# Will this change to a Trainium2 kernel pass its check?

The kernel runs 4 model parts in a row (lintf, samvit, mingru, tinystar) on the 8 cores of one Trainium2 chip. It is written with Tile and Bass and kept as a source tree under src/, which a build step joins into one file. The check builds it, runs it in the instruction-level simulator with the race detector on, and compares the outputs with a reference. The source before the change passes.

## The change

~~~diff
--- a/src/common/kit.py
+++ b/src/common/kit.py
@@ -10,6 +10,6 @@
         self.tc, self.nc, self.ins, self.outs = tc, tc.nc, ins, outs
         nc = tc.nc
         self.pe, self.act, self.dve, self.pool, self.sp = nc.tensor, nc.scalar, nc.vector, nc.gpsimd, nc.sync
-        self.t, self.banks, self.w, self.slot_of = {}, [], {}, {}
+        self.t, self.banks, self.w, self.slot_of, self.filler = {}, [], {}, {}, None
         self.sems = {name: tc.alloc_semaphore(f"lane_{name}") for name in ("pe", "act", "dve", "pool", "vectors", "vectors_pool")}
 
--- a/src/common/mm.py
+++ b/src/common/mm.py
@@ -6,10 +6,24 @@
             pe.wait(*marks[0])
         inst = pe.engine.matmul(out, lhsT, rhs, start=i == 0, stop=i == len(mms) - 1)
     return pe.count(inst, last)
+class Filler:
+    def __init__(self, chains):
+        self.todo = [(mm, i == 0, i == len(c) - 1) for c in map(list, chains) for i, mm in enumerate(c)]
+        self.marks = []
+    def put(self, s, n):
+        some = bool(self.todo)
+        for (out, lhsT, rhs), first, last in self.todo[:n]:
+            inst = s.pe.engine.matmul(out, lhsT, rhs, start=first, stop=last)
+            if last:
+                self.marks.append(s.pe.count(inst))
+        del self.todo[:n]
+        return some
 def idle(k, s, n, b, after=()):
     s.pe.wait(*after)
     ones, out = k.t["ones"], k.banks[b]
-    for i in range(n):
+    while n and k.filler and k.filler.put(s, 4):
+        n -= 1
+    for _ in range(n):
         inst = s.pe.engine.matmul(out[:, :], ones[:], ones[:, 0:1].broadcast_to([128, 512]), start=True, stop=True)
     if n:
         s.pe.count(inst, [out])
--- a/src/lintf/plan.py
+++ b/src/lintf/plan.py
@@ -31,7 +31,7 @@
 ]
 TP, COLS, K, V, STATE, Q, TOTAL = (0, 1, 4, 5), 7, 2, 3, (4, 5), 6, 7
 REST = {
-    1: dict(den=0, num=1, out=2, norm=(3, 4), ring=(5, 6, 7), rows=0),
+    1: dict(den=0, num=1, out=2, norm=(3, 4), ring=(7, 5, 6), rows=0),
     0: dict(den=0, num=1, out=2, norm=(3, 0), ring=(1, 2, 3), rows=0),
 }
 
--- a/src/samvit/bias.py
+++ b/src/samvit/bias.py
@@ -29,12 +29,17 @@
     for i in range(PAIRS):
         s.dve.tensor_scalar(sel[:, i, :], select[:], k.t["sam_bpair"][:, i : i + 1], None, OP.mult)
     s.holds(row, win, select, sel, k.t["sam_bpair"])
-def build(k, s):
-    win, sel, pb = k.t["sam_bwin"], k.t["sam_bsels"], k.t["sam_pb"]
-    for g, copy in enumerate((s.act.copy, s.dve.tensor_copy)):
-        out = bank(k, plan.BIAS[g], [P, 3, P])
-        mms = [(out[:, i, :], sel[:, 3 * g + i, PAD - 8 * a : PAD - 8 * a + P], win[:, :, PAD - 8 * a : PAD - 8 * a + 64]) for i in range(3) for a in range(SHIFTS)]
-        m = mm.chain(s.pe, mms)
-        copy(pb[:, 3 * g : 3 * g + 3, :], out, after=[m], last=[k.banks[plan.BIAS[g]]])
-    s.holds(win, sel, pb)
+def filler(k):
+    win, sel = k.t["sam_bwin"], k.t["sam_bsels"]
+    window = lambda a: win[:, :, PAD - 8 * a : PAD - 8 * a + 64]
+    placed = lambda j, a: sel[:, j, PAD - 8 * a : PAD - 8 * a + P]
+    outs = [bank(k, b, [P, 3, P]) for b in plan.BIAS]
+    return mm.Filler([[(outs[g][:, i, :], placed(3 * g + i, a), window(a)) for i in range(3) for a in range(SHIFTS)] for g in range(2)])
+def collect(k, s):
+    k.filler.put(s, len(k.filler.todo))
+    for g, m in enumerate(k.filler.marks):
+        b = plan.BIAS[g]
+        s.dve.tensor_copy(k.t["sam_pb"][:, 3 * g : 3 * g + 3, :], bank(k, b, [P, 3, P]), after=[m], last=[k.banks[b]])
+    s.holds(k.t["sam_bwin"], k.t["sam_bsels"], k.t["sam_pb"])
+    k.filler = None
 
--- a/src/samvit/plan.py
+++ b/src/samvit/plan.py
@@ -35,7 +35,7 @@
     ("odd", "sam_rows", [64, 768], BF, "sam_q"),
     ("odd", "lin_rows0", [64, 512], BF, "sam_pt"),
 ]
-BIAS = (0, 2)
+BIAS = (5, 6)
 NORM_A, K, V, Q = (4, 5), 6, (7, 4), 5
 S, PT, DEN, MIX = (6, 7), (4, 5), 0, 1
 OUT, NORM_M = 2, (3, 0)
--- a/src/schedule.py
+++ b/src/schedule.py
@@ -55,15 +55,15 @@
         query.run(k, s)
     with section(k, "sam_bias_in") as s:
         sam_bias.prepare(k, s)
-    with section(k, "sam_bias") as s:
-        sam_bias.build(k, s)
     vectors.load(k, "samvit", k.pool)
     vectors.load(k, "mingru", k.pool)
     with section(k, "cols_lintf") as s:
         vectors.columns(k, s, "lintf", 2)
+    k.filler = sam_bias.filler(k)
     with section(k, "lin_attend1") as s:
         x2 = lin_second.output(k, s, 1, mix.mixed(k, s, 1, mix.state(k, s)))
         ready = lin_second.normed(k, s, 1, *x2)
+        sam_bias.collect(k, s)
         tables.use(k, "gelu")
         ring = Ring(*lin_plan.REST[1]["ring"])
         lin_second.down(k, s, ring, 1, x2[0], lin_second.up(k, s, ring, ready))
~~~

## Review

The diff turns the bias products into filler that mm.idle issues on banks 5 and 6, with collection later in lin_attend1. Where in src/ are idle, Ring, the banks, sam_pb, sam_bsels and sam_bwin used, and in which files does the code that shares them lie?

~~~text
$ grep -rnE 'idle\(|Ring\(|ring\.|sam_pb|sam_bsels|sam_bwin|REST|plan\.BIAS|def bank' src
src/tinystar/keys.py:32:    ring = Ring(*plan.TURN)
src/tinystar/keys.py:34:        b, credit = ring.take()
src/tinystar/keys.py:40:        ring.free(b, copy(tt[:, c], ps[:, MAIN]))
src/tinystar/second.py:19:    ring = Ring(*plan.MLP)
src/tinystar/second.py:24:        ring.free(b, next(copies)(dst, out.rearrange("p m (r c) -> p m r c", c=N), after=[m], last=[k.banks[b]]))
src/samvit/bias.py:33:    win, sel, pb = k.t["sam_bwin"], k.t["sam_bsels"], k.t["sam_pb"]
src/samvit/bias.py:35:        out = bank(k, plan.BIAS[g], [P, 3, P])
src/samvit/bias.py:38:        copy(pb[:, 3 * g : 3 * g + 3, :], out, after=[m], last=[k.banks[plan.BIAS[g]]])
src/samvit/plan.py:3:    ("odd", "sam_pb", [P, 6, P], BF),
src/samvit/plan.py:12:    ("odd", "sam_bsels", [96, 6, 184], BF, "sam_p"),
src/samvit/plan.py:18:    ("odd", "sam_bwin", [96, 2, 120], BF, "sam_mix"),
src/samvit/second.py:20:    ring = Ring(*plan.MLP)
src/samvit/second.py:25:        ring.free(b, s.dve.tensor_tensor(own[:, at, :], out[:, :, 0:N], x2[:, at, :], OP.add, after=[sent], last=[k.banks[b]]))
src/schedule.py:68:        ring = Ring(*lin_plan.REST[1]["ring"])
src/schedule.py:84:        ring = Ring(*lin_plan.REST[0]["ring"])
src/schedule.py:88:        rows.to_rows(k, s, k.t["lin_y0"], k.t["lin_rows0"][:], lin_plan.REST[0]["rows"], [m])
src/schedule.py:99:        rows.to_rows(k, s, k.t["lin_y1"], k.t["lin_rows1"][:], lin_plan.REST[1]["rows"])
src/common/mm.py:9:def idle(k, s, n, b, after=()):
src/common/norm.py:26:        mm.idle(k, s, idle[0], banks[1])
src/common/norm.py:31:    mm.idle(k, s, idle[1], idle[2])
src/common/arena.py:48:def bank(k, i, shape, dtype=F32, base=0):
src/common/gelu.py:7:        ms, (b, credit) = range(lo, min(lo + per, hts)), ring.take()
src/common/gelu.py:13:        out += [ring.free(b, m)] * len(ms)
src/common/gelu.py:18:        ms, (b, credit) = range(lo, lo + per), ring.take()
src/setup.py:17:        mm.idle(k, s, 18, 0, [consts.make(k, s)])
src/lintf/mix.py:16:    b = plan.REST[half]
src/lintf/mix.py:24:    mm.idle(k, s, 3 * half, b["out"])
src/lintf/query.py:15:    mm.idle(k, s, 3, plan.REST[1]["num"])
src/lintf/norm_in.py:16:    mm.idle(k, s, 2, plan.TP[0], [m])
src/lintf/norm_in.py:23:    mm.idle(k, s, 3, plan.K)
src/lintf/plan.py:33:REST = {
src/lintf/second.py:6:    b = plan.REST[half]
src/lintf/second.py:11:    mm.idle(k, s, half, b["norm"][0])
src/lintf/second.py:16:    b, x2, x2b = plan.REST[half], k.t["lin_x2"], k.t["lin_x2b"]
src/lintf/second.py:31:        m = ring.free(b, s.dve.tensor_tensor(y[:], out, k.t["lin_x2"][:], OP.add, after=[m, xf], last=[k.banks[b]]))
~~~

The list showed idle in mix.py:24, lintf/second.py:11, norm.py:26 and 31, Ring in schedule.py:68, and tiles sam_bsels over sam_p and sam_bwin over sam_mix. What does schedule.py, named by the diff, run before, in and after lin_attend1, and does any section between use sam_pb?

~~~text
$ cat -n src/schedule.py | sed -n '26,104p'
26	from src.tinystar import queries
27	from src.tinystar import second as tin_second
28	SLOTS = 16
29	FLAT = "p a b -> p (a b)"
30	ORDER = [*range(16), 0, 6, 7, 8, 9, 10, 11, 12, 13, 1, 2]
31	PLANS = (consts.PLAN, vectors.PLAN, lin_plan.TENSORS, sam_plan.TENSORS, min_plan.TENSORS, tin_plan.TENSORS)
32	def run(tc, ins, outs):
33	    with ExitStack() as es:
34	        k = Kit(tc, ins, outs)
35	        es.enter_context(arena.placed(k, PLANS, SLOTS, min_plan.APART))
36	        k.gathers = outputs.gathers(k)
37	        es.enter_context(exchange.opened(k, k.gathers))
38	        es.enter_context(tc.manual_schedule())
39	        groups = [*lin_loads.loads(ins), *sam_loads.loads(ins), *min_loads.loads(ins), *tin_loads.loads(ins)]
40	        groups[16:16] = [tin_loads.past(ins, "k"), tin_loads.past(ins, "v")]
41	        take = Stream(k, groups, ORDER).take
42	        setup.first(k, take)
43	        take(2)
44	        setup.zeros(k)
45	        lintf(k, take)
46	        samvit(k, take)
47	        mingru(k, take)
48	        tinystar(k, take)
49	def lintf(k, take):
50	    with section(k, "lin_in") as s:
51	        state.run(k, s, norm_in.run(k, s, norm_in.stats(k, s)))
52	    exchange.all_gather(k, "state", k.t["lin_parts"][:], k.t["lin_part"][:].rearrange(FLAT), "R p c -> S p R c")
53	    take(7, sent="lin_part")
54	    with section(k, "lin_q") as s:
55	        query.run(k, s)
56	    with section(k, "sam_bias_in") as s:
57	        sam_bias.prepare(k, s)
58	    with section(k, "sam_bias") as s:
59	        sam_bias.build(k, s)
60	    vectors.load(k, "samvit", k.pool)
61	    vectors.load(k, "mingru", k.pool)
62	    with section(k, "cols_lintf") as s:
63	        vectors.columns(k, s, "lintf", 2)
64	    with section(k, "lin_attend1") as s:
65	        x2 = lin_second.output(k, s, 1, mix.mixed(k, s, 1, mix.state(k, s)))
66	        ready = lin_second.normed(k, s, 1, *x2)
67	        tables.use(k, "gelu")
68	        ring = Ring(*lin_plan.REST[1]["ring"])
69	        lin_second.down(k, s, ring, 1, x2[0], lin_second.up(k, s, ring, ready))
70	    tables.use(k, "ln_exp")
71	    with section(k, "cols_samvit") as s:
72	        vectors.columns(k, s, "samvit", 3)
73	def first_half_mixed(k):
74	    with section(k, "lin_mixed0") as s:
75	        mix.mixed(k, s, 0)
76	def first_half_output(k):
77	    with section(k, "lin_output0") as s:
78	        lin_second.output(k, s, 0, None)
79	def first_half_norm(k):
80	    with section(k, "lin_norm0") as s:
81	        lin_second.normed(k, s, 0, None, None)
82	def first_half_mlp(k):
83	    with section(k, "lin_mlp0") as s:
84	        ring = Ring(*lin_plan.REST[0]["ring"])
85	        marks = lin_second.up(k, s, ring)
86	        tables.use(k, "ln_exp")
87	        m = lin_second.down(k, s, ring, 0, None, marks)
88	        rows.to_rows(k, s, k.t["lin_y0"], k.t["lin_rows0"][:], lin_plan.REST[0]["rows"], [m])
89	        s.holds(k.t["lin_rows0"])
90	def samvit(k, take):
91	    with section(k, "sam_norm") as s:
92	        project_in.normed(k, s)
93	    with section(k, "sam_kv") as s:
94	        project_in.keys_values(k, s)
95	    exchange.pair_swap(k, "kv", [(k.t["sam_k"][:, 1], k.t["sam_k"][:, 0]), (k.t["sam_v"][64:128, :], k.t["sam_v"][0:64, :])])
96	    take(4)
97	    with section(k, "sam_q") as s:
98	        project_in.queries(k, s)
99	        rows.to_rows(k, s, k.t["lin_y1"], k.t["lin_rows1"][:], lin_plan.REST[1]["rows"])
100	        s.holds(k.t["lin_rows1"], k.t["lin_y1"])
101	    outputs.send(k, "y0", 1)
102	    vectors.load(k, "tinystar", k.pool)
103	    first_half_mixed(k)
104	    with section(k, "sam_attention") as s:
~~~

schedule.py:64-69 showed mix.state, mixed, output, normed, then Ring(7, 5, 6) after the change, with up and down; no call in lines 60-72 names sam_pb. Following Ring from schedule.py:68 and the gelu.py hits: how does common/ring.py read in full?

~~~text
$ grep -rnE . src/common/ring.py
1:class Ring:
2:    def __init__(self, *banks):
3:        self.banks, self.at, self.credit = banks, 0, {}
4:    def take(self):
5:        b = self.banks[self.at % len(self.banks)]
6:        self.at += 1
7:        return b, self.credit.get(b, ())
8:    def free(self, b, mark):
9:        self.credit[b] = [mark]
10:        return mark
~~~

The Ring hit at schedule.py:68 feeds lin_second.up and down, and gelu.py:7 takes ring banks. What does lintf/second.py do with banks, norms and the ring in output, normed, up and down?

~~~text
$ cat -n src/lintf/second.py | sed -n '1,40p'
1	from src.common import gelu, mm, norm, project
2	from src.common.kit import OP, P
3	from src.lintf import plan
4	from src.lintf.config import EPS, HT, KT, N, WIDTH
5	def output(k, s, half, mixed):
6	    b = plan.REST[half]
7	    x, mix, x2, x2b = k.t["lin_x"], k.t["lin_mix"], k.t["lin_x2"], k.t["lin_x2b"]
8	    residual = lambda m: (x[:, m * P : (m + 1) * P], k.t["ident"][:, half * N : half * N + N])
9	    w = mm.column_blocks([k.w["lin_wo"]], KT)
10	    out, m = project.project(k, s, b["out"], w, lambda kt: mix[:, kt, :], KT, KT, N, "lintf_b_o", residual, ready=lambda kt: [mixed])
11	    mm.idle(k, s, half, b["norm"][0])
12	    xb, xf = project.split_sum(k, s, "lin", out, b["out"], [m])
13	    s.holds(x, mix, x2, x2b, k.t["ident"], k.t["vec_lintf"], k.slot_of["lin_wo"])
14	    return xf, xb
15	def normed(k, s, half, xf, xb):
16	    b, x2, x2b = plan.REST[half], k.t["lin_x2"], k.t["lin_x2b"]
17	    idle = (3 * half, 4 * half, b["ring"][0])
18	    ready = norm.feature_norm(k, s, "lin", x2[:], x2b[:], k.t["lin_hn"], range(KT), WIDTH, EPS, "lintf_g_m", "lintf_b_m", b["norm"], (xf, xb), idle)
19	    s.holds(x2, x2b, *(k.t["lin_" + n] for n in ("sq", "c", "t", "rstd", "hn")), k.t["ones"], k.t[EPS], k.t["cols_lintf"])
20	    return ready
21	def up(k, s, ring, ready=(None,) * KT):
22	    h, hid = k.t["lin_hn"], k.t["lin_hid"]
23	    w = mm.column_blocks([k.w["lin_up0"], k.w["lin_up1"]], 8)
24	    marks = gelu.up(k, s, ring, lambda kt: h[:, kt, :], ready, w, KT, HT, N, "lintf_b_mup", hid)
25	    s.holds(h, hid, k.t["ident"], k.t["vec_lintf"], k.slot_of["lin_up0"], k.slot_of["lin_up1"])
26	    return marks
27	def down(k, s, ring, half, xf=None, ready=(None,) * HT):
28	    hid, y = k.t["lin_hid"], k.t[f"lin_y{half}"]
29	    w = mm.row_blocks([k.w["lin_down0"], k.w["lin_down1"]], 8)
30	    for _, b, out, m in gelu.down(k, s, ring, hid, ready, w, HT, KT, N, "lintf_b_mdown"):
31	        m = ring.free(b, s.dve.tensor_tensor(y[:], out, k.t["lin_x2"][:], OP.add, after=[m, xf], last=[k.banks[b]]))
32	    s.holds(hid, y, k.t["lin_x2"], k.t["ident"], k.t["vec_lintf"], k.slot_of["lin_down0"], k.slot_of["lin_down1"])
33	    return m
~~~

ring.py:4-7 showed that take returns credit.get(b, ()), so banks 5 and 6 of the fresh Ring carry no credit at first take although collect reads them; second.py:17 passes ring[0], now bank 7, to idle. Following gelu.up and gelu.down from second.py:24 and 30: what does the first matmul on each ring bank wait for?

~~~text
$ cat -n src/common/gelu.py | sed -n '1,40p'
1	from src.common import mm, vectors
2	from src.common.arena import bank
3	from src.common.kit import ACT, P
4	def up(k, s, ring, h, ready, w, kts, hts, n, bias, hid):
5	    per, out = 512 // n, []
6	    for lo in range(0, hts, per):
7	        ms, (b, credit) = range(lo, min(lo + per, hts)), ring.take()
8	        hp = bank(k, b, [P, len(ms), n])
9	        mms = [vectors.bias_mm(k, hp[:, m - lo, :], bias, m, n) for m in ms]
10	        mms += mm.features(lambda m: hp[:, m - lo, :], w, h, range(kts), ms, lambda kt: [ready[kt]])
11	        m = mm.chain(s.pe, mms, after=credit)
12	        m = s.act.activation(hid[:, lo : lo + len(ms), :], hp, ACT.Gelu_apprx_tanh, after=[m], last=[k.banks[b]])
13	        out += [ring.free(b, m)] * len(ms)
14	    return out
15	def down(k, s, ring, hid, ready, w, hts, mts, n, bias=None, bias_n=None, parts=1):
16	    per = mts // parts
17	    for lo in range(0, mts, per):
18	        ms, (b, credit) = range(lo, lo + per), ring.take()
19	        out = bank(k, b, [P, per, n])
20	        mms = list(mm.features(lambda m: out[:, m - lo, :], w, lambda kt: hid[:, kt, :], range(hts), ms, lambda kt: [ready[kt]]))
21	        nb = bias_n or n
22	        mms += [vectors.bias_mm(k, out[:, m - lo, 0:nb], bias, m, nb) for m in ms] if bias else []
23	        yield lo, b, out, mm.chain(s.pe, mms, after=credit)
~~~

gelu.py:9-13 showed bias_mm first on each bank that gelu.up takes, with only credit as its wait and the ready marks on the feature products; collect copies on s.dve after normed. Following s.pe.wait, count and last=[bank] to the Kit of the diff: does common/kit.py hold wait, count, last or section?

~~~text
$ cat -n src/common/kit.py | sed -n '1,80p'
1	from concourse import mybir
2	BF = mybir.dt.bfloat16
3	F32 = mybir.dt.float32
4	ACT = mybir.ActivationFunctionType
5	OP = mybir.AluOpType
6	X = mybir.AxisListType.X
7	P = 128
8	class Kit:
9	    def __init__(self, tc, ins, outs):
10	        self.tc, self.nc, self.ins, self.outs = tc, tc.nc, ins, outs
11	        nc = tc.nc
12	        self.pe, self.act, self.dve, self.pool, self.sp = nc.tensor, nc.scalar, nc.vector, nc.gpsimd, nc.sync
13	        self.t, self.banks, self.w, self.slot_of = {}, [], {}, {}
14	        self.sems = {name: tc.alloc_semaphore(f"lane_{name}") for name in ("pe", "act", "dve", "pool", "vectors", "vectors_pool")}
~~~

kit.py:8-14 showed engines, containers and semaphores, but no wait or last. sems on line 14 are the lead: which file of src/ defines wait, count and holds, and what do their lines contain?

~~~text
$ grep -rnE 'def (wait|count|holds|section|chain|bias_mm|features|feature_norm|__getattr__|__enter__|__exit__|use)\b|last=\(|add_dep|sem_wait|wait_ge|then_inc|^(HT|KT|N|WIDTH)\b|HT, |manual_' src
src/tinystar/config.py:1:N = 12
src/tinystar/config.py:3:WIDTH = 768
src/tinystar/config.py:4:KT = 6
src/tinystar/config.py:7:HT = 3
src/tinystar/second.py:6:from src.tinystar.config import EPS, FOLD, FROM, HT, KT, N, WIDTH
src/tinystar/second.py:20:    marks = gelu.up(k, s, ring, lambda kt: hh[:, :, kt, :], [None] * KT, up, KT, HT, 8 * N, "tinystar_b_up", hid)
src/tinystar/second.py:22:    for lo, b, out, m in gelu.down(k, s, ring, hid, marks, down, HT, KT, 8 * N, parts=2):
src/samvit/config.py:1:N = 64
src/samvit/config.py:2:WIDTH = 768
src/samvit/config.py:3:KT = 6
src/samvit/config.py:5:HT = 12
src/samvit/second.py:5:from src.samvit.config import EPS, FOLD, HT, KT, N, WIDTH
src/samvit/second.py:21:    marks = gelu.up(k, s, ring, lambda kt: hh[:, :, kt, :], [None] * KT, up, KT, HT, 2 * N, "samvit_b_up", hid)
src/samvit/second.py:22:    for lo, b, out, m in gelu.down(k, s, ring, hid, marks, down, HT, KT, 2 * N, "samvit_b_down", bias_n=N, parts=2):
src/schedule.py:38:        es.enter_context(tc.manual_schedule())
src/common/mm.py:1:def chain(pe, mms, after=(), last=()):
src/common/mm.py:17:def transposes(pe, pairs, ident, after=(), last=()):
src/common/mm.py:22:def features(out, w, x, kts, mts, ready=None):
src/common/norm.py:6:def inverse_root(k, s, out, var, scale, eps, after, last=()):
src/common/norm.py:9:def reciprocal(k, s, out, in_, eps, after, last=()):
src/common/norm.py:16:def feature_norm(k, s, tag, x, xb, h, kts, width, eps, gain, shift, banks, after, idle=(0, 0, 0)):
src/common/section.py:7:    def wait(self, *marks):
src/common/section.py:10:                self.engine.wait_ge(lane.sem, n)
src/common/section.py:12:    def count(self, inst, last=()):
src/common/section.py:13:        inst.then_inc(self.sem, 1)
src/common/section.py:18:    def __getattr__(self, name):
src/common/section.py:20:        def counted(*args, after=(), last=(), **kw):
src/common/section.py:29:    def holds(self, *tensors):
src/common/section.py:36:def section(k, name):
src/common/stream.py:34:                    queue.dma_start(out=select(view), in_=src).then_inc(sem, 16)
src/common/stream.py:45:            k.sp.nop().then_inc(self.gates, 1)
src/common/tables.py:2:def use(k, name):
src/common/vectors.py:25:                queue.dma_start(out=dst, in_=src).then_inc(sem, 16)
src/common/vectors.py:34:def bias_mm(k, out, name, chunk, n):
src/mingru/config.py:3:N = 40
src/mingru/config.py:5:WIDTH = 512
src/mingru/config.py:6:KT = 4
src/mingru/config.py:8:HT = 12
src/mingru/second.py:5:from src.mingru.config import CT, EPS, HT, KT, N, WIDTH
src/mingru/second.py:18:    outs, marks = [bank(k, b, [P, HT, N]) for b in (plan.GATE, plan.UP)], []
(47 lines in all)
~~~

The list put wait, count, holds and section in src/common/section.py:7-36, but did not print HT, KT and N for lintf. Reading that file from line 1: what do last and holds emit, does wait keep a per-engine record of marks, and does anything order PE behind DVE beyond explicit marks?

~~~text
$ cat -n src/common/section.py | sed -n '1,60p'
1	from contextlib import contextmanager
2	NAMES = ("pe", "act", "dve", "pool")
3	class Lane:
4	    def __init__(self, name, engine, sem, done):
5	        self.engine, self.sem, self.done, self.n, self.passed = engine, sem, done, 0, {}
6	        self.serial = name == "pool"
7	    def wait(self, *marks):
8	        for lane, n in filter(None, marks):
9	            if self.passed.get(id(lane), 0) < n:
10	                self.engine.wait_ge(lane.sem, n)
11	                self.passed[id(lane)] = n
12	    def count(self, inst, last=()):
13	        inst.then_inc(self.sem, 1)
14	        self.n += 1
15	        if last:
16	            self.done.setdefault((self.sem, self.n), []).extend(t[:] for t in last)
17	        return self, self.n
18	    def __getattr__(self, name):
19	        call = getattr(self.engine, name)
20	        def counted(*args, after=(), last=(), **kw):
21	            self.wait(*after, (self, self.n) if self.serial else None)
22	            return self.count(call(*args, **kw), last)
23	        return counted
24	class Section:
25	    def __init__(self, k):
26	        self.done, self.held = {}, []
27	        self.lanes = [Lane(n, getattr(k, n), k.sems[n], self.done) for n in NAMES]
28	        self.pe, self.act, self.dve, self.pool = self.lanes
29	    def holds(self, *tensors):
30	        self.held += [t[:] for t in tensors]
31	    def close(self):
32	        for lane in self.lanes:
33	            if lane.n:
34	                self.done.setdefault((lane.sem, lane.n), []).extend(self.held)
35	@contextmanager
36	def section(k, name):
37	    s = Section(k)
38	    with k.tc.tile_critical(name=name, done=s.done):
39	        yield s
40	        s.close()
~~~

section.py:7-30 showed that wait emits wait_ge for the given marks and count records last only in done; holds also adds to held, so inside a section explicit marks order PE behind DVE. second.py:18 leads to norm.feature_norm: which lane makes the ready marks, are they earlier than collect on DVE, and which banks and idles does it use?

~~~text
$ cat -n src/common/norm.py | sed -n '1,60p'
1	from src.common import mm, vectors
2	from src.common.arena import bank
3	from src.common.kit import ACT, OP, P
4	def spread(ap, n, m):
5	    return ap.unsqueeze(1).broadcast_to([P, n, m])
6	def inverse_root(k, s, out, var, scale, eps, after, last=()):
7	    m = s.act.activation(out, var, ACT.Ln, bias=k.t[eps][:], scale=scale, after=after, last=last)
8	    return s.act.activation(out, out, ACT.Exp, scale=-0.5, after=[m])
9	def reciprocal(k, s, out, in_, eps, after, last=()):
10	    m = s.act.activation(out, in_, ACT.Ln, bias=k.t[eps][:] if eps else 0.0, after=after, last=last)
11	    return s.act.activation(out, out, ACT.Exp, scale=-1.0, after=[m])
12	def affine(s, who, out, in_, g, b, after):
13	    if who == "act":
14	        return s.act.activation(out, in_, ACT.Identity, bias=b, scale=g, after=after)
15	    return s.dve.tensor_scalar(out, in_, g, b, OP.mult, OP.add, after=after)
16	def feature_norm(k, s, tag, x, xb, h, kts, width, eps, gain, shift, banks, after, idle=(0, 0, 0)):
17	    _, nd, n = x.shape
18	    nk = len(kts)
19	    sq, t, rstd = k.t[f"{tag}_sq"], k.t[f"{tag}_t"], k.t[f"{tag}_rstd"]
20	    src, m = x, after[0]
21	    if shift is not None:
22	        tot = bank(k, banks[0], [P, n])
23	        m = mm.chain(s.pe, ((tot, k.t["ones"][:], xb[:, kt, :]) for kt in kts), after=[after[1]])
24	        src = k.t[f"{tag}_c"][:]
25	        m = s.dve.scalar_tensor_tensor(src, spread(tot, nd, n), -1.0 / width, x, OP.mult, OP.add, after=[m, after[0]], last=[k.banks[banks[0]]])
26	        mm.idle(k, s, idle[0], banks[1])
27	    centred = m
28	    m = s.act.activation(sq[:], src, ACT.Square, after=[m])
29	    var = bank(k, banks[1], [P, n])
30	    m = mm.chain(s.pe, ((var, k.t["ones"][:], sq[:, kt, :]) for kt in kts), after=[m], last=[sq])
31	    mm.idle(k, s, idle[1], idle[2])
32	    for lo, hi in ((0, nd), (nd, nk)):
33	        if hi > lo:
34	            g = s.dve.tensor_tensor(t[:, lo:hi, :], src[:, kts[lo] : kts[lo] + hi - lo, :], vectors.spread(k, gain, lo, hi, n), OP.mult, after=[centred])
35	    m = inverse_root(k, s, rstd[:], var, 1.0 / width, eps, [m], last=[k.banks[banks[1]]])
36	    out = h if shift is None else t
37	    m = s.dve.tensor_tensor(out[:, 0:nk, :], t[:, 0:nk, :], spread(rstd[:], nk, n), OP.mult, after=[m, g])
38	    if shift is not None:
39	        m = s.dve.tensor_tensor(h[:, 0:nk, :], t[:, 0:nk, :], vectors.spread(k, shift, 0, nk, n), OP.add, after=[m])
40	    return [m] * nk
~~~

norm.py:39-40 showed every ready mark is the DVE shift addition, issued before collect's copies; idles sit at lines 26 and 31. From gelu.py:9-11: what does mm.chain wait for through after and each product's marks, and does the tuple of vectors.bias_mm carry any mark?

~~~text
$ grep -rnE 'def (chain|bias_mm|features|idle|bank)|marks|wait\(|count\(|return \(?(k|out|bank|pe|[a-z]+, )|start=|yield |for i, ' src/common
src/common/mm.py:1:def chain(pe, mms, after=(), last=()):
src/common/mm.py:3:    pe.wait(*after)
src/common/mm.py:4:    for i, (out, lhsT, rhs, *marks) in enumerate(mms):
src/common/mm.py:5:        if marks:
src/common/mm.py:6:            pe.wait(*marks[0])
src/common/mm.py:7:        inst = pe.engine.matmul(out, lhsT, rhs, start=i == 0, stop=i == len(mms) - 1)
src/common/mm.py:8:    return pe.count(inst, last)
src/common/mm.py:9:def idle(k, s, n, b, after=()):
src/common/mm.py:10:    s.pe.wait(*after)
src/common/mm.py:13:        inst = s.pe.engine.matmul(out[:, :], ones[:], ones[:, 0:1].broadcast_to([128, 512]), start=True, stop=True)
src/common/mm.py:15:        s.pe.count(inst, [out])
src/common/mm.py:18:    pe.wait(*after)
src/common/mm.py:21:    return pe.count(inst, last)
src/common/mm.py:22:def features(out, w, x, kts, mts, ready=None):
src/common/mm.py:24:        for i, m in enumerate(mts):
src/common/mm.py:25:            yield (out(m), w(kt, m), x(kt), ready(kt)) if ready and i == 0 else (out(m), w(kt, m), x(kt))
src/common/rank0.py:13:            chips[arm.logical // CORES] = chips.get(arm.logical // CORES, 0) + peer(arm).peer_dma_mask.bit_count()
src/common/section.py:7:    def wait(self, *marks):
src/common/section.py:8:        for lane, n in filter(None, marks):
src/common/section.py:12:    def count(self, inst, last=()):
src/common/section.py:17:        return self, self.n
src/common/section.py:21:            self.wait(*after, (self, self.n) if self.serial else None)
src/common/section.py:22:            return self.count(call(*args, **kw), last)
src/common/section.py:39:        yield s
src/common/arena.py:48:def bank(k, i, shape, dtype=F32, base=0):
src/common/stream.py:19:    pieces = [(lambda v, i=i: v[:, :, i, :], w[:, :].rearrange("(k p) n -> p k n", p=P)) for i, w in enumerate(ws)]
src/common/stream.py:20:    return pieces, (kk // P, len(ws), n)
src/common/project.py:9:    return out, mm.chain(s.pe, mms + (product + rest if late else rest + product))
src/common/project.py:12:    return m, s.dve.tensor_copy(k.t[f"{tag}_x2"][:], out, after=[m], last=[k.banks[b]])
src/common/vectors.py:14:PLACE = {name: (layer, sum(n for _, n in rows[:i])) for layer, rows in ROWS.items() for i, (name, _) in enumerate(rows)}
src/common/vectors.py:30:    return k.t[f"cols_{layer}"][:, at + chunk : at + chunk + 1]
src/common/vectors.py:33:    return k.t[f"cols_{layer}"][:, at + lo : at + hi].unsqueeze(2).broadcast_to([P, hi - lo, n])
src/common/vectors.py:34:def bias_mm(k, out, name, chunk, n):
src/common/vectors.py:36:    return out, k.t[f"vec_{layer}"][:], k.t["ident"][:, at + chunk : at + chunk + 1].broadcast_to([P, n])
src/common/vectors.py:39:    return out, k.t["ident"][:, at + chunk : at + chunk + 1].broadcast_to([P, m]), k.t[f"vec_{layer}"][:]
src/common/gelu.py:14:    return out
src/common/gelu.py:23:        yield lo, b, out, mm.chain(s.pe, mms, after=credit)
src/common/ring.py:7:        return b, self.credit.get(b, ())
~~~

mm.py:3-7 waits for after and for a fourth element; vectors.py:36 returns three elements, so bias_mm carries no mark and no credit holds bank 5 back from collect's copy. Following mix.py:16-24 from the idle list: do mix.state or mixed touch banks 5 or 6 while filler products lie there?

~~~text
$ cat -n src/lintf/mix.py | sed -n '1,40p'
1	from src.common import mm, norm
2	from src.common.arena import bank
3	from src.common.kit import OP, P
4	from src.lintf import plan
5	from src.lintf.config import DEN_EPS, KT, N
6	def state(k, s):
7	    parts, sbd = k.t["lin_parts"], k.t["lin_sbd"]
8	    tot = bank(k, plan.TOTAL, [P, KT, 65])
9	    m = mm.chain(s.pe, ((tot.rearrange("p a b -> p (a b)"), k.t["ident"][:], parts[:, r, :]) for r in range(8)))
10	    ksum = s.dve.tensor_copy(k.t["lin_ksum"][:], tot[:, :, 64:65], after=[m])
11	    top = s.act.copy(sbd[0:64, :, 0:64], tot[0:64, :, 0:64], after=[ksum])
12	    low = s.dve.tensor_copy(sbd[64:128, :, 64:128], tot[64:128, :, 0:64])
13	    s.holds(parts, sbd, k.t["lin_ksum"], k.t["ident"], k.banks[plan.TOTAL])
14	    return ksum, top, low
15	def mixed(k, s, half, state=(None, None, None)):
16	    b = plan.REST[half]
17	    q, qk, r, mix = k.t["lin_q"], k.t["lin_qk"], k.t["lin_r"], k.t["lin_mix"]
18	    cols = slice(half * N, half * N + N)
19	    m = s.dve.tensor_tensor(qk[:], q[:, :, cols], k.t["lin_ksum"][:].broadcast_to([P, KT, N]), OP.mult, after=[state[0]])
20	    den, num = bank(k, b["den"], [P, KT * N]), bank(k, b["num"], [P, KT, N])
21	    m = mm.chain(s.pe, [(den, k.t["ones_bd"][:], qk[:].rearrange("p a b -> p (a b)"))], after=[m])
22	    n = mm.chain(s.pe, ((num[:, i, :], k.t["lin_sbd"][:, i, :], q[:, i, cols]) for i in range(KT)), after=state[1:])
23	    flat = r[:].rearrange("p a b -> p (a b)")
24	    mm.idle(k, s, 3 * half, b["out"])
25	    m = norm.reciprocal(k, s, flat, den, DEN_EPS, [m], last=[k.banks[b["den"]]])
26	    m = s.dve.tensor_tensor(mix[:], num, r[:], OP.mult, after=[m, n], last=[k.banks[b["num"]]])
27	    s.holds(q, qk, r, mix, k.t["lin_sbd"], k.t["lin_ksum"], k.t["ones_bd"], k.t[DEN_EPS])
28	    return m
~~~

mix.py:8 uses plan.TOTAL, 7 by the diff's context, and line 20 den and num, 0 and 1; neither line touches 5 or 6, though the idle on line 24 can now issue filler on bank 5; den waits for the first read of bank 7 through line 19, and num (line 22) for the other two. Left open: the bytes of sam_bsels and sam_bwin during lin_attend1. Which tensors lie in odd, and over what?

~~~text
$ grep -rnE '\("odd"|^    \("even", "lin_(hid|hn|x2|c|t|sq|y1)"|lintf/config|^(HT|N|SHIFTS|APART) =|^N, |HT =' src
src/tinystar/config.py:1:N = 12
src/tinystar/config.py:7:HT = 3
src/tinystar/plan.py:9:    ("odd", "tin_a_sq", [P, 4, 12], BF),
src/tinystar/plan.py:10:    ("odd", "tin_a_c", [P, 4, 12], F32),
src/tinystar/plan.py:11:    ("odd", "tin_a_t", [P, 6, 12], F32),
src/tinystar/plan.py:12:    ("odd", "tin_a_rstd", [P, 12], F32),
src/tinystar/plan.py:13:    ("odd", "tin_h", [P, 6, 12], BF),
src/tinystar/plan.py:14:    ("odd", "tin_qs", [P, 6, 12], BF),
src/tinystar/plan.py:15:    ("odd", "tin_m1", [P, 144], F32),
src/tinystar/plan.py:16:    ("odd", "tin_m2", [P, 144], F32),
src/tinystar/plan.py:17:    ("odd", "tin_m3", [P, 144], BF),
src/tinystar/plan.py:18:    ("odd", "tin_m", [72, 2], F32),
src/tinystar/plan.py:19:    ("odd", "tin_d", [72, 2, 72], BF),
src/tinystar/plan.py:20:    ("odd", "tin_p", [P, 7, 144], BF),
src/tinystar/plan.py:21:    ("odd", "tin_rinv", [P, 144], F32),
src/tinystar/plan.py:22:    ("odd", "tin_mix", [P, 6, 12], BF),
src/tinystar/plan.py:23:    ("odd", "tin_tmp", [P, 6, 6], BF),
src/tinystar/plan.py:24:    ("odd", "tin_x2", [P, 6, 12], F32),
src/tinystar/plan.py:25:    ("odd", "tin_x2b", [P, 6, 12], BF),
src/tinystar/plan.py:26:    ("odd", "tin_sq", [P, 6, 12], BF),
src/tinystar/plan.py:27:    ("odd", "tin_c", [P, 6, 12], F32),
src/tinystar/plan.py:28:    ("odd", "tin_t", [P, 6, 12], F32),
src/tinystar/plan.py:29:    ("odd", "tin_rstd", [P, 12], F32),
src/tinystar/plan.py:30:    ("odd", "tin_hn", [P, 6, 12], BF),
src/tinystar/plan.py:32:    ("odd", "tin_hid", [P, 3, 96], BF),
src/tinystar/plan.py:33:    ("odd", "tin_part", [P, 8, 72], BF),
src/tinystar/plan.py:35:    ("odd", "tin_y", [P, 6, 12], BF),
src/samvit/config.py:1:N = 64
src/samvit/config.py:5:HT = 12
src/samvit/plan.py:3:    ("odd", "sam_pb", [P, 6, P], BF),
src/samvit/plan.py:4:    ("odd", "sam_h", [P, 6, 64], BF),
src/samvit/plan.py:7:    ("odd", "sam_q", [P, 6, P], BF),
src/samvit/plan.py:8:    ("odd", "sam_mx", [P, 6], F32),
src/samvit/plan.py:9:    ("odd", "sam_p", [P, 6, P], BF),
src/samvit/plan.py:10:    ("odd", "sam_pt", [P, 6, P], BF),
src/samvit/plan.py:11:    ("odd", "sam_hid", [P, 12, P], BF, "sam_p"),
src/samvit/plan.py:12:    ("odd", "sam_bsels", [96, 6, 184], BF, "sam_p"),
src/samvit/plan.py:13:    ("odd", "sam_rinv", [P, 6, 64], F32),
src/samvit/plan.py:14:    ("odd", "sam_t", [P, 6, 64], F32, "sam_rinv"),
src/samvit/plan.py:15:    ("odd", "sam_brow", [96, 256], BF, "sam_rinv"),
(74 lines in all)
~~~

The last output, cut at 40 of 74 lines, put sam_bsels over sam_p (samvit/plan.py:12) but did not show lintf's tensors, N or HT, so byte sharing in odd stays open. The bank 5 hazard needs none of them: its second Ring take has empty credit. Does the check on the changed kernel report that race?

## Verdict

1. The change moves the bias products to banks 5 and 6, issues them in mm.idle and collect, and makes collect copy both banks to sam_pb on DVE inside lin_attend1, after normed and before Ring(7, 5, 6).
2. Before, sam_bias was its own section on banks 0 and 2, with copies waiting for mm.chain marks, away from this ring.
3. Now DVE waits for filler.marks, so the copies read finished products. PE reuse of bank 5 is the other side. A new Ring has empty credit (ring.py:3, 7), and collect's mark never reaches it.
4. Bank 7 comes first. Its earlier readers are mix.py:10-12; PE waits for them through mix.py:19-22. Bank 7 is closed.
5. The second take is bank 5, in gelu.up or, with one group, in gelu.down. bias_mm has no mark (vectors.py:36). The ready marks are norm.py:39's DVE addition, which precedes collect's copies. Gelu's ACT mark waits for PE (gelu.py:12). section.py:7-16 adds no hidden wait. PE can overwrite bank 5 while DVE reads it; bank 6 likewise on a third take. Starting with bank 7 gives time, not order. This fires.
6. Blocking: the filler has no waits of its own and PE issues the rest before the copies; no cycle was found on these lines.
7. Open: whether lintf tensors share sam_bsels' or sam_bwin's bytes during lin_attend1. It weighs less than step 5.

Forecast: data race.

## The check

~~~text
tile_stack_lintf_samvit_mingru_tinystar.py: 50 modules, 1527 lines
E   concourse.bass_interp.WorkerRaceCondition: Worker process crashed during simulation: 1 (exit code 1), 2 (exit code 1), 3 (exit code 1), 4 (exit code 1), 5 (exit code 1), 6 (exit code 1), 7 (exit code 1), 8 (exit code 1)
E   Worker 1 raised bass_rust.PsumBankConflict: PSUM bank conflict (core 0): PE WRITE(bank5) and the earlier DVE READ(bank5) both use PSUM bank 5, partitions 0-31, and nothing orders them: the earlier instruction is DVE instruction #50 and engine PE is only synchronized with DVE instructions through #49. Two engines may not access one 2048-byte PSUM bank within the same 32-partition quadrant at the same time, reads included and whether or not their bytes overlap (here partitions 0-127 on DVE and 0-127 on PE): the bank is one single-ported RAM per partition and the hardware does not arbitrate. On trn2 the NEFF runs to completion and NRT reports TRAINIUM_NC_ERROR_TYPE_PSUM_COLLISION (NRT_EXEC_COMPLETED_WITH_ERR, code 1004), a colliding read can return corrupted data and a colliding Activation or DVE write is mostly dropped; measured for every pairing of a PE write, an Activation read or write and a DVE read or write in one block, clean across quadrants and across banks. Order the two with a semaphore wait, or put them on different banks. (neuron-cc's scheduler fences such pairs, in a p
E   Prior Instruction I-712 : DVE TensorCopy wait:S[lane_pe]>=21 out=[dt.bfloat16@timed_kernel/sam_pb_138_set:[[768, 128], [1, 384]]] in=[dt.float32@bank5_set:[[512, 128], [1, 384]]]  update:S[lane_dve]++1 layer=timed_kernel
E   Current Instruction I-759 :  PE Matmult out=[dt.float32@bank5_set:[[512, 128], [1, 64]]] in=[dt.bfloat16@timed_kernel/ident_94_set+24:[[128, 128], [0, 64]], dt.bfloat16@timed_kernel/vec_lintf_101_set:[[128, 128], [1, 128]]] start_tensor_calc=True stop_tensor_calc=False tile_size=(128, 128) tile_position=(0, 0)  layer=timed_kernel
E   Prior READ AP: PhysicalAccessPattern(ap=[[512, 128], [1, 384]], offset=0, dtype=dt.float32, dynamic_ap_info=None, memref='bank5', memsetref='bank5_set', shape_register=None, bass_ap=None)
E   Current WRITE AP: PhysicalAccessPattern(ap=[[512, 128], [1, 64]], offset=0, dtype=dt.float32, dynamic_ap_info=None, memref='bank5', memsetref='bank5_set', shape_register=None, bass_ap=None)
E   Prior Instruction Traceback:
E     File "test_sim_stack_lintf_samvit_mingru_tinystar.py", line 1161, in test_tile_stack_lintf_samvit_mingru_tinystar
E       _rtest()
E     File "test_sim_stack_lintf_samvit_mingru_tinystar.py", line 867, in test_tile_stack_lintf_samvit_mingru_tinystar
E       _ret = tile_stack_lintf_samvit_mingru_tinystar_kernel(tc, ins, outs)
E     File "src/main.py:6, in tile_stack_lintf_samvit_mingru_tinystar_kernel
E       schedule__run(tc, ins, outs)
E     File "src/schedule.py:45, in schedule__run
E       schedule__lintf(k, take)
E     File "src/schedule.py:66, in schedule__lintf
E       samvit_bias__collect(k, s)
E     File "src/samvit/bias.py:42, in samvit_bias__collect
E       s.dve.tensor_copy(k.t["sam_pb"][:, 3 * g : 3 * g + 3, :], common_arena__bank(k, b, [common_kit__P, 3, common_kit__P]), after=[m], last=[k.banks[b]])
E     File "src/common/section.py:22, in counted
E       return self.count(call(*args, **kw), last)
E   Current Instruction Traceback:
E     File "test_sim_stack_lintf_samvit_mingru_tinystar.py", line 1161, in test_tile_stack_lintf_samvit_mingru_tinystar
E       _rtest()
E     File "test_sim_stack_lintf_samvit_mingru_tinystar.py", line 867, in test_tile_stack_lintf_samvit_mingru_tinystar
E       _ret = tile_stack_lintf_samvit_mingru_tinystar_kernel(tc, ins, outs)
E     File "src/main.py:6, in tile_stack_lintf_samvit_mingru_tinystar_kernel
E       schedule__run(tc, ins, outs)
E     File "src/schedule.py:45, in schedule__run
E       schedule__lintf(k, take)
E     File "src/schedule.py:69, in schedule__lintf
E       lintf_second__down(k, s, ring, 1, x2[0], lintf_second__up(k, s, ring, ready))
E     File "src/lintf/second.py:24, in lintf_second__up
E       marks = common_gelu__up(k, s, ring, lambda kt: h[:, kt, :], ready, w, lintf_config__KT, lintf_config__HT, lintf_config__N, "lintf_b_mup", hid)
E     File "src/common/gelu.py:11, in common_gelu__up
E       m = common_mm__chain(s.pe, mms, after=credit)
E     File "src/common/mm.py:7, in common_mm__chain
E       inst = pe.engine.matmul(out, lhsT, rhs, start=i == 0, stop=i == len(mms) - 1)
E   (The other workers' errors are in this exception's `raised`, and on stderr.)
1 failed
~~~

## Finding the cause

The check named the bank 5 conflict: collect's DVE copy, DVE instruction 50, against the first matmul of gelu.up's chain on bank 5, with PE synchronized through 49. Following sam_bias.collect from its traceback, to see both sides of a cure: what does bias.py hold now around its lines 32 to 45?

~~~text
$ cat -n src/samvit/bias.py | sed -n '1,46p'
1	import numpy as np
2	from concourse.bass import AP, ds
3	from src.common import mm
4	from src.common.arena import bank
5	from src.common.kit import OP, P
6	from src.samvit import plan
7	SHIFTS, HEADS, PAIRS = 8, 12, 6
8	ROWS = SHIFTS * HEADS
9	PAD = 56
10	def tables():
11	    select, of_pair = np.zeros((ROWS, PAD + P), np.float32), np.zeros((ROWS, PAIRS), np.float32)
12	    for b in range(SHIFTS):
13	        for h in range(HEADS):
14	            select[HEADS * b + h, PAD + 64 * (h % 2) + SHIFTS - 1 - b] = 1.0
15	            of_pair[HEADS * b + h, h // 2] = 1.0
16	    return select, of_pair
17	def load(k, queue):
18	    table = k.ins["samvit_pos_bias"][:, :].tensor
19	    for b in range(SHIFTS):
20	        rows = AP(tensor=table, offset=384 + b, ap=[[1023, HEADS], [1, 256]])
21	        queue.dma_start(out=k.t["sam_brow"][HEADS * b : HEADS * b + HEADS, :], in_=rows)
22	    for name, values in zip(("sam_bsel", "sam_bpair"), tables()):
23	        constant = k.nc.inline_tensor(values, name=f"{name}_values")
24	        queue.dma_start(out=k.t[name][:], in_=constant[:, :])
25	def prepare(k, s):
26	    row, win, select, sel = (k.t["sam_b" + n] for n in ("row", "win", "sel", "sels"))
27	    s.pool.tensor_copy(win[:, 0, :], row[:, 64:184])
28	    s.pool.tensor_copy(win[:, 1, :], row[:, ds(128 - k.pid % 2 * 128, 120)])
29	    for i in range(PAIRS):
30	        s.dve.tensor_scalar(sel[:, i, :], select[:], k.t["sam_bpair"][:, i : i + 1], None, OP.mult)
31	    s.holds(row, win, select, sel, k.t["sam_bpair"])
32	def filler(k):
33	    win, sel = k.t["sam_bwin"], k.t["sam_bsels"]
34	    window = lambda a: win[:, :, PAD - 8 * a : PAD - 8 * a + 64]
35	    placed = lambda j, a: sel[:, j, PAD - 8 * a : PAD - 8 * a + P]
36	    outs = [bank(k, b, [P, 3, P]) for b in plan.BIAS]
37	    return mm.Filler([[(outs[g][:, i, :], placed(3 * g + i, a), window(a)) for i in range(3) for a in range(SHIFTS)] for g in range(2)])
38	def collect(k, s):
39	    k.filler.put(s, len(k.filler.todo))
40	    for g, m in enumerate(k.filler.marks):
41	        b = plan.BIAS[g]
42	        s.dve.tensor_copy(k.t["sam_pb"][:, 3 * g : 3 * g + 3, :], bank(k, b, [P, 3, P]), after=[m], last=[k.banks[b]])
43	    s.holds(k.t["sam_bwin"], k.t["sam_bsels"], k.t["sam_pb"])
44	    k.filler = None
~~~

The byte sharing of sam_bsels and sam_bwin with tensors of lin_attend1 stayed open in the review. Following lintf/plan.py from the diff: which regions hold lin_hid, lin_hn and the other tensors that lin_attend1 writes?

~~~text
$ cat -n src/lintf/plan.py | sed -n '1,38p'
1	from src.common.kit import BF, F32, P
2	TENSORS = [
3	    ("even", "lin_x", [P, 512], BF),
4	    ("even", "lin_st", [P, 6], F32),
5	    ("even", "lin_mv", [P, 2], F32),
6	    ("even", "lin_rs", [P, 1], F32),
7	    ("even", "lin_xn", [P, 512], BF),
8	    ("even", "lin_h", [P, 4, P], BF),
9	    ("even", "lin_min", [P, 512], F32),
10	    ("even", "lin_k", [P, 512], BF),
11	    ("even", "lin_v", [P, 4, 129], BF),
12	    ("even", "lin_part", [P, 4, 65], BF),
13	    ("recv", "lin_parts", [P, 8, 260], BF),
14	    ("even", "lin_q", [P, 4, P], BF),
15	    ("even", "lin_sbd", [P, 4, P], BF),
16	    ("even", "lin_ksum", [P, 4, 1], F32),
17	    ("even", "lin_qk", [P, 4, 64], BF),
18	    ("even", "lin_r", [P, 4, 64], F32, "lin_xn"),
19	    ("even", "lin_mix", [P, 4, 64], BF),
20	    ("even", "lin_x2", [P, 4, 64], F32),
21	    ("even", "lin_x2b", [P, 4, 64], BF, "lin_xn"),
22	    ("even", "lin_sq", [P, 4, 64], BF),
23	    ("even", "lin_c", [P, 4, 64], F32, "lin_k"),
24	    ("even", "lin_t", [P, 4, 64], F32, "lin_v"),
25	    ("even", "lin_rstd", [P, 64], F32, "lin_part"),
26	    ("even", "lin_hn", [P, 4, 64], BF),
27	    ("even", "lin_hid", [P, 16, 64], BF, "lin_min"),
28	    ("even", "lin_y0", [P, 4, 64], BF),
29	    ("even", "lin_y1", [P, 4, 64], BF),
30	    ("even", "lin_rows1", [64, 512], BF, "lin_h"),
31	]
32	TP, COLS, K, V, STATE, Q, TOTAL = (0, 1, 4, 5), 7, 2, 3, (4, 5), 6, 7
33	REST = {
34	    1: dict(den=0, num=1, out=2, norm=(3, 4), ring=(7, 5, 6), rows=0),
35	    0: dict(den=0, num=1, out=2, norm=(3, 0), ring=(1, 2, 3), rows=0),
36	}
~~~

lintf/plan.py:3-30 put lintf's tensors that lin_attend1 computes in even, away from samvit's odd entries, and bias.py:40-42 showed collect discarding the marks of its copies. Does handing these marks to the new Ring as credit make the kernel pass?

The message names a PSUM bank conflict: the DVE copy of bank 5 into sam_pb (bias.py:42), DVE instruction 50, is not ordered with the PE matmul that starts gelu.up's second chain on bank 5. PE was synchronized with DVE through 49. Ring is built after collect with an empty credit (ring.py:3), so take returned no mark for bank 5, and bias_mm carries none (vectors.py:36). The ready marks come from norm.py:39, issued on DVE before the copy. The change set this off with BIAS = (5, 6) in samvit/plan.py and the collect call ahead of Ring in schedule.py: bias.py:42 drops the copy's mark. Bank 6, third in the ring, has the same gap in gelu.down.

~~~diff
--- a/src/samvit/bias.py
+++ b/src/samvit/bias.py
@@ -37,9 +37,11 @@
     return mm.Filler([[(outs[g][:, i, :], placed(3 * g + i, a), window(a)) for i in range(3) for a in range(SHIFTS)] for g in range(2)])
 def collect(k, s):
     k.filler.put(s, len(k.filler.todo))
+    copied = []
     for g, m in enumerate(k.filler.marks):
         b = plan.BIAS[g]
-        s.dve.tensor_copy(k.t["sam_pb"][:, 3 * g : 3 * g + 3, :], bank(k, b, [P, 3, P]), after=[m], last=[k.banks[b]])
+        copied.append((b, s.dve.tensor_copy(k.t["sam_pb"][:, 3 * g : 3 * g + 3, :], bank(k, b, [P, 3, P]), after=[m], last=[k.banks[b]])))
     s.holds(k.t["sam_bwin"], k.t["sam_bsels"], k.t["sam_pb"])
     k.filler = None
+    return copied
 
--- a/src/schedule.py
+++ b/src/schedule.py
@@ -63,9 +63,11 @@
     with section(k, "lin_attend1") as s:
         x2 = lin_second.output(k, s, 1, mix.mixed(k, s, 1, mix.state(k, s)))
         ready = lin_second.normed(k, s, 1, *x2)
-        sam_bias.collect(k, s)
+        copied = sam_bias.collect(k, s)
         tables.use(k, "gelu")
         ring = Ring(*lin_plan.REST[1]["ring"])
+        for b, m in copied:
+            ring.free(b, m)
         lin_second.down(k, s, ring, 1, x2[0], lin_second.up(k, s, ring, ready))
     tables.use(k, "ln_exp")
     with section(k, "cols_samvit") as s:
~~~

The kernel likely passes: the chain on bank 5 in gelu.up and the one on bank 6 in gelu.down then wait for the DVE copies, while bank 7 still goes first. No cycle is likely, since the copies wait only for PE matmuls issued earlier.

~~~text
tile_stack_lintf_samvit_mingru_tinystar.py: 50 modules, 1531 lines
Relative error of output 0 in the simulator: 2.576e-03
Relative error of output 1 in the simulator: 3.557e-03
Relative error of output 2 in the simulator: 4.698e-03
Relative error of output 3 in the simulator: 5.228e-03
1 passed
~~~

The fix was run again with one part left out at a time (lines of the changed kernel):
- src/samvit/bias.py:40: needed; without it: E   NameError: name 'copied' is not defined
- src/samvit/bias.py:42: needed; without it: E   concourse.bass_interp.WorkerRaceCondition: Worker process crashed during simulation: 1 (exit code 1), 2 (exit code 1), 3 (exit code 1), 4 (exit code 1), 5 (exit code 1), 6 (exit code 1), 7 (exit c
- src/samvit/bias.py:45: needed; without it: E   TypeError: 'NoneType' object is not iterable
- src/schedule.py:66: needed; without it: E   NameError: name 'copied' is not defined
- src/schedule.py:69: needed; without it: E   concourse.bass_interp.WorkerRaceCondition: Worker process crashed during simulation: 1 (exit code 1), 2 (exit code 1), 3 (exit code 1), 4 (exit code 1), 5 (exit code 1), 6 (exit code 1), 7 (exit c

## Why

The change places the bias products in banks 5 and 6, and collect copies them to sam_pb on DVE before schedule.py builds a new Ring(7, 5, 6). That Ring starts with empty credit (ring.py:3), so gelu.up's chain on bank 5 began with no wait for the copy; its ready marks come from an earlier DVE addition (norm.py:39). The check reported PsumBankConflict: the copy is DVE instruction 50, PE synchronized through 49. Handing the copies' marks to ring.free made the kernel pass; without that loop WorkerRaceCondition returned. The printed conflict names bank 5; no run isolates bank 6. In lin_attend1, the Ring's first use of a bank read earlier in that section failed where PE had no wait reaching that read, and held where it had one, through credit or, for bank 7, mix.py's waits.

Read before the verdict: src/schedule.py:26-104, src/lintf/second.py:1-40, src/common/gelu.py:1-40, src/common/kit.py:1-80, src/common/section.py:1-60, src/common/norm.py:1-60, src/lintf/mix.py:1-40.
